# Will this change to a Trainium2 kernel pass its check?

The kernel runs 3 model parts in a row (falcon3, mt5d, qwen306) on the 8 cores of one Trainium2 chip. It is written with Tile and Bass and kept as a source tree under src/, which a build step joins into one file. The check builds it, runs it in the instruction-level simulator with the race detector on, and compares the outputs with a reference. The source before the change passes.

## The change

~~~diff
--- a/src/falcon3/plan.py
+++ b/src/falcon3/plan.py
@@ -1,5 +1,5 @@
 from src.common.arena import BF16, F32
-from src.common.stages import F_ATT, F_DOWN, F_FFN, F_FFN2, F_FRONT, F_WO, F_WO2, M_MID, M_OUT, M_QKV, M_SELF, Q_QKV
+from src.common.stages import F_ATT, F_DOWN, F_FFN, F_FFN2, F_FRONT, F_WO, F_WO2, M_CO, M_FFN, M_MID, M_OUT, M_QKV, M_SELF, Q_FFN, Q_OUT
 EARLY = (F_FRONT, F_FRONT)
 class Plan:
     def __init__(self, a):
@@ -12,16 +12,16 @@
         self.wo = A.take("f_wo", [128, 16, 256], BF16, (F_FRONT, F_WO2))
         B = a.region("B0"), a.region("B1")
         self.gate, self.up = ([r.take(f"f_{n}{g}", [128, 4, 1024], BF16, (F_FRONT, F_FFN)) for g in range(4)] for r, n in zip(B, ("gate", "up")))
-        self.down = a.region("C").take("f_down", [128, 8, 2048], BF16, (F_FFN, M_QKV))
+        self.down = a.region("C").take("f_down", [128, 8, 2048], BF16, (F_FFN, M_CO))
         E = a.region("E")
         self.mix_all = [E.take(f"f_mix_all{t}", [128, 8, 256], BF16, (F_ATT, F_WO2)) for t in range(2)]
         self.x1_all = [E.take(f"f_x1_all{t}", [128, 8, 256], BF16, (F_WO, F_FFN2)) for t in range(2)]
-        self.x1_own = E.take("f_x1_own", [128, 8, 64], BF16, (F_WO2, M_OUT))
+        self.x1_own = E.take("f_x1_own", [128, 8, 64], BF16, (F_WO2, Q_FFN))
         self.ssq_all = E.take("f_ssq_all", [8, 256], F32, (F_WO, F_FFN))
         self.part_in = [a.region(r, at).take(f"f_part_in{i}", [128, 8, n], BF16, live) for i, (r, at, n, live) in enumerate((
-            ("E", 0, 192, (F_DOWN, M_QKV)), ("A", 18, 320, (M_MID, M_OUT))))]
+            ("E", 0, 192, (F_DOWN, M_QKV)), ("A", 18, 320, (M_FFN, Q_FFN))))]
         self.part = [a.region("E", 8 + 3 * i).take(f"f_part{i}", [128, 8, n], BF16, (F_DOWN, last)) for i, (n, last) in enumerate((
-            (192, M_SELF), (320, M_OUT)))]
+            (192, M_SELF), (320, Q_FFN)))]
         self.junk = a.region("E", 8).take("f_junk", [128, 2048], BF16, EARLY)
         S = a.region("S", 0, 8)
         self.q, self.k, self.v = (S.take(f"f_{n}", [128, 2, 256], BF16, (F_FRONT, F_ATT)) for n in "qkv")
@@ -46,10 +46,10 @@
         self.p = [T.take(f"f_p{t}", [128, 256], BF16, (F_ATT, F_ATT)) for t in range(2)]
         self.pT = [T.take(f"f_pT{t}", [128, 2, 128], BF16, (F_ATT, F_ATT)) for t in range(2)]
         self.x_own = a.region("S", 19).take("f_x_own", [128, 2, 256], BF16, (F_FRONT, F_ATT))
-        self.hid = a.region("S", 0).take("f_hid", [128, 8, 256], BF16, (F_FFN, M_QKV))
+        self.hid = a.region("S", 0).take("f_hid", [128, 8, 256], BF16, (F_FFN, M_CO))
         self.act = [a.region("S", 4 + 3 * t).take(f"f_act{t}", [128, 256], F32, (F_FFN, F_FFN2)) for t in range(2)]
         self.glu = [a.region("S", 16 + 2 * t).take(f"f_glu{t}", [128, 2, 256], F32, (F_FFN, F_FFN2)) for t in range(2)]
         Y = a.region("S", 8, 5)
-        self.y0T = Y.take("f_y0T", [128, 16, 32], BF16, (F_DOWN, M_OUT))
-        self.y0r = Y.take("f_y0r", [32, 2048], BF16, (M_OUT, Q_QKV))
+        self.y0T = Y.take("f_y0T", [128, 16, 32], BF16, (F_DOWN, Q_OUT))
+        self.y0r = Y.take("f_y0r", [32, 2048], BF16, (M_OUT, Q_OUT))
 
--- a/src/mt5d/cross.py
+++ b/src/mt5d/cross.py
@@ -1,8 +1,7 @@
 from src.common import softmax
 from src.common.arena import BF16
 from src.common.kernel import X
-from src.common.warm import warm
-from src.mt5d import qkv
+from src.mt5d import memory, qkv
 from src.mt5d.config import GROUPS, SCALE
 def scores(k, g):
     p = k.m
@@ -36,14 +35,14 @@
     p.qk_in = qkv.factored(k, p.qk[:, 0:1, :], k.bank[6], 1, qkv.product(k, p.wcq, k.bank[6]))
     full = [scores(k, g) for g in range(3)]
     exp = [exps(k, g, full[g]) for g in range(3)]
-    warm(k, 7, 8)
+    memory.values(k, (6, 7), k.A, k.act.copy)
     rows = [softmax.divide(k, p.cp[g][:], p.small[:, 4 * g + 1:4 * g + 2], exp[g], p.small[:, 4 * g + 3:4 * g + 4], k.A if g == 1 else None)
             for g in range(3)]
     turns = []
     for g in range(3):
-        turns.append(turned(k, g, rows[g], turns[0] if g == 2 else None))
+        turns.append(turned(k, g, rows[g], turns[0] if g == 2 else p.cv_in))
     b = k.bank[0]
-    k.P.wait(exp[0])
+    k.P.wait(exp[0], p.cv_in)
     for g in range(3):
         k.P.wait(turns[g])
         for head, token, n, row in GROUPS[g]:
--- a/src/mt5d/load.py
+++ b/src/mt5d/load.py
@@ -8,8 +8,8 @@
     k.m.w_in[name] = [k.w.load(dst, dst[:].rearrange("p (c m) n -> p c (m n)", m=2), src)]
 def head_columns(k, name):
     dst = getattr(k.m, "w" + name)
-    src = k.ins["mt5d_w_" + name][:, ds(k.head * 128, 128)].rearrange("(c p m) n -> c p m n", p=128, m=2)
-    k.m.w_in["w" + name] = [k.w.load(dst, dst[:, 2 * c:2 * c + 2, :], src[c]) for c in range(3)]
+    src = k.ins["mt5d_w_" + name][:, ds(k.head * 128, 128)].rearrange("(c p m) n -> m p c n", p=128, m=2)
+    k.m.w_in["w" + name] = [k.w.load(dst, dst[:, m::2, :], src[m]) for m in range(2)]
 def head_rows(k, name):
     dst = getattr(k.m, "w" + name)
     k.m.w_in["w" + name] = [k.w.load(dst, dst[:], k.ins["mt5d_w_" + name][ds(k.head * 128, 128), :])]
@@ -19,10 +19,12 @@
     for n in ("ck", "cv"):
         dst = getattr(p, "w" + n)
         p.w_in["w" + n] = [k.w.load(dst, dst[:], ins["mt5d_w_" + n][:, ds(k.head * 128, 128)].rearrange("(p kt) n -> p kt n", kt=6))]
-def attention(k):
+def self_attention(k):
     for n in "qkv":
         head_columns(k, n)
+def cross_attention(k):
     head_rows(k, "o")
+    memory(k)
     head_columns(k, "cq")
     head_rows(k, "co")
 def ffn(k):
--- a/src/mt5d/memory.py
+++ b/src/mt5d/memory.py
@@ -1,34 +1,33 @@
 from src.common.arena import BF16
-BANKS = (6, 7, 0, 1, 2)
-def turn(k):
+def turn(k, banks):
     p, c = k.m, k.c
     p.memT_in = []
     k.P.wait(*p.w_in["mem"])
-    for t, bank in enumerate(BANKS):
+    for t, bank in enumerate(banks):
         b = k.bank[bank].bitcast(BF16)
         for j in range(6):
             full = k.pe.transpose(b[:, 128 * j:128 * j + 128], p.mem[:, t, j::6], c.ident[:])
         line, copy = (k.A, k.act.copy) if t % 2 else (k.V, k.dve.tensor_copy)
         line.wait(k.P.up(full))
         p.memT_in.append(line.up(copy(p.memT[:, :, 128 * t:128 * t + 128], b[:, 0:768].rearrange("p (j n) -> p j n", j=6))))
-def keys(k):
+def keys(k, banks):
     p = k.m
     k.P.wait(*p.memT_in, *p.w_in["wck"])
-    for bank, lo, hi, line, copy in ((3, 0, 512, k.V, k.dve.tensor_copy), (4, 512, 640, k.A, k.act.copy)):
+    for bank, lo, hi, line, copy in ((banks[0], 0, 512, k.V, k.dve.tensor_copy), (banks[1], 512, 640, k.A, k.act.copy)):
         b = k.bank[bank]
         for j in range(6):
             mm = k.pe.matmul(b[:, 0:hi - lo], p.wck[:, j, :], p.memT[:, j, lo:hi], start=j == 0, stop=j == 5)
         line.wait(k.P.up(mm))
         line.up(copy(p.ck[:, lo:hi], b[:, 0:hi - lo]))
-def values(k):
+def values(k, banks, line, copy):
     p = k.m
     k.P.wait(*p.memT_in, *p.w_in["wcv"])
-    for bank, lo, hi, line, copy in ((5, 0, 4, k.A, k.act.copy), (6, 4, 5, k.V, k.dve.tensor_copy)):
+    for bank, lo, hi in ((banks[0], 0, 4), (banks[1], 4, 5)):
         b = k.bank[bank]
         for t in range(lo, hi):
             for j in range(6):
                 mm = k.pe.matmul(b[:, 128 * (t - lo):128 * (t - lo) + 128], p.memT[:, j, 128 * t:128 * t + 128], p.wcv[:, j, :],
                                  start=t == lo and j == 0, stop=j == 5, skip_group_check=True)
         line.wait(k.P.up(mm))
-        line.up(copy(p.cv[:, lo:hi, :], b[:, 0:128 * (hi - lo)].rearrange("p (t n) -> p t n", n=128)))
+        p.cv_in = line.up(copy(p.cv[:, lo:hi, :], b[:, 0:128 * (hi - lo)].rearrange("p (t n) -> p t n", n=128)))
 
--- a/src/mt5d/plan.py
+++ b/src/mt5d/plan.py
@@ -1,11 +1,11 @@
 from src.common.arena import BF16, F32
-from src.common.stages import F_DOWN2, F_FFN2, F_FRONT, F_WO2, M_CO, M_CROSS, M_FFN, M_OUT, M_QKV, M_SELF, Q_ATT, Q_QKV
+from src.common.stages import F_DOWN, F_DOWN2, F_FFN2, F_FRONT, M_CO, M_CROSS, M_FFN, M_OUT, M_QKV, M_SELF, Q_ATT, Q_QKV
 class Plan:
     def __init__(self, a):
         self.w_in = {}
-        C = a.region("C")
-        self.mem = C.take("m_mem", [128, 5, 768], BF16, (F_FRONT, F_WO2))
-        self.memT = C.take("m_memT", [128, 6, 640], BF16, (F_FRONT, F_WO2))
+        A = a.region("A", 24, 15)
+        self.mem = A.take("m_mem", [128, 5, 768], BF16, (F_DOWN, M_CROSS))
+        self.memT = A.take("m_memT", [128, 6, 640], BF16, (F_DOWN, M_CROSS))
         D = a.region("D")
         for n in ("wck", "wcv", "wq", "wk", "wv", "wcq"):
             setattr(self, n, D.take("m_" + n, [128, 6, 128], BF16, (F_FRONT, M_CROSS)))
--- a/src/qwen306/load.py
+++ b/src/qwen306/load.py
@@ -18,4 +18,9 @@
         paired(k, n, "w_" + n[1:])
 def values(k, lo, hi):
     past(k, "v_past", "qwen306_v_past", lo, hi)
+def rest(k):
+    plain(k, "wo", "w_o")
+    paired(k, "gate", "w_gate")
+    paired(k, "up", "w_up")
+    plain(k, "down", "w_down")
 
--- a/src/qwen306/plan.py
+++ b/src/qwen306/plan.py
@@ -1,14 +1,14 @@
 from src.common.arena import BF16, F32
-from src.common.stages import F_FFN2, M_CO, M_SELF, Q_ATT, Q_FFN, Q_OUT, Q_QKV
+from src.common.stages import F_FFN2, M_CO, M_FFN, M_SELF, Q_ATT, Q_FFN, Q_OUT, Q_QKV
 class Plan:
     def __init__(self, a):
         self.w_in = {}
         B = a.region("B1")
         self.v_past = B.take("q_v_past", [128, 16, 4, 128], BF16, (F_FFN2 + 1, Q_ATT))
         self.k_rows = B.take("q_k_rows", [128, 16, 4, 128], BF16, (F_FFN2 + 1, Q_QKV))
-        self.kT = a.region("C", 16).take("q_kT", [128, 16, 512], BF16, (M_SELF, Q_ATT))
+        self.kT = a.region("C", 16).take("q_kT", [128, 16, 512], BF16, (M_FFN, Q_ATT))
         C = a.region("C")
-        self.gate, self.up = (C.take("q_" + n, [128, 8, 384], BF16, (M_SELF, Q_FFN)) for n in ("gate", "up"))
+        self.gate, self.up = (C.take("q_" + n, [128, 8, 384], BF16, (M_FFN, Q_FFN)) for n in ("gate", "up"))
         self.sum1 = a.region("X").take("q_sum1", [128, 8, 128], BF16, (M_CO, Q_OUT))
         self.sum2 = a.region("B0", 29.5).take("q_sum2", [128, 8, 128], BF16, (M_CO, Q_OUT))
         A = a.region("A")
@@ -42,7 +42,7 @@
         self.g = E.take("q_g", [128, 2, 48], F32, live)
         self.act = E.take("q_act", [128, 48], F32, live)
         self.hid = E.take("q_hid", [128, 3, 16], BF16, live)
-        S = a.region("S", 8, 5)
+        S = a.region("S", 13, 5)
         self.y2T = S.take("q_y2T", [128, 8, 16], BF16, (Q_FFN, Q_OUT))
         self.y2r = S.take("q_y2r", [16, 1024], BF16, (Q_FFN, Q_OUT))
 
--- a/src/schedule.py
+++ b/src/schedule.py
@@ -26,8 +26,8 @@
         load.qkv(k)
         k.sp_rank = k.sp.partition_id()
         k.head = k.sp_rank % m_config.ACTIVE
-        m_load.memory(k)
         load.wo(k)
+        load.gate_up(k, 0, "gate")
         k.c.make_rest(k)
         front.run(k, attention.start)
         warm(k, 7, 2)
@@ -38,26 +38,23 @@
     attention.send(k, 1)
     with Section(k):
         front.own_x(k)
-        memory.turn(k)
-        memory.keys(k)
+        warm(k, 4, 11)
     for t in range(2):
         with Section(k):
             if t == 0:
                 k.w.hold_sent(p.mix[1])
                 k.w.depth = 4
-                load.gate_up(k, 0, "gate")
+                load.gate_up(k, 0, "up")
             wo.run(k, t)
         wo.send(k, t)
     with Section(k):
         wo.squares(k)
         wo.residual(k)
-        memory.values(k)
-        warm(k, 4, 12)
+        warm(k, 4, 14)
     wo.send_squares(k)
     wo.send_residual(k)
     with Section(k):
         k.w.hold_sent(p.x1g[1])
-        load.gate_up(k, 0, "up")
         load.gate_up(k, 1)
         ffn.start(k, 0)
     with Section(k):
@@ -73,82 +70,77 @@
     p = k.m
     with Section(k):
         k.w.hold_sent(k.f.part[0])
-        m_load.attention(k)
+        m_load.self_attention(k)
         qkv.masks(k)
-        down.product(k, range(6, 13))
+        down.product(k, (6, 7))
     with Section(k):
         tables(k, LN_EXP)
         qkv.begin(k, reduce.add_up(k, 0, 4, k.V))
-        down.product(k, (13,))
+        down.product(k, (8,))
     qkv.send(k, p.h)
     with Section(k):
         p.norm.factors(k.bank[5])
-        down.product(k, (14, 15))
+        down.product(k, (9,))
     qkv.send_factors(k)
     with Section(k):
         k.w.hold_sent(p.h)
-        m_load.ffn(k)
-        q_load.front(k)
-        warm(k, 7, 6)
+        m_load.cross_attention(k)
+        down.product(k, (10, 11))
     with Section(k):
         m_attention.run(k)
         out.parts(k, "wo", (0, 1, 2))
     out.send(k)
     with Section(k):
         k.w.hold_sent(p.part)
-        q_load.plain(k, "wo", "w_o")
-        warm(k, 7, 10)
+        m_load.ffn(k)
+        memory.turn(k, (5, 6, 7, 0, 3))
     with Section(k):
         out.take(k, 4)
         p.norm.begin(p.x[:], "mt5d_g_c", p.x_in, p.h)
+        memory.keys(k, (1, 2))
     qkv.send(k, p.h)
     with Section(k):
         p.norm.factors(k.bank[5])
-        warm(k, 7, 8)
     qkv.send_factors(k)
-    down.send(k, 1)
     with Section(k):
         k.w.hold_sent(p.h)
         q_load.keys(k, 0, 8)
-        q_load.values(k, 0, 2)
+        q_load.front(k)
+        down.product(k, (12, 13))
+    with Section(k):
         cross.run(k)
         out.parts(k, "wco", (1, 2, 3))
     out.send(k)
     with Section(k):
         k.w.hold_sent(p.part)
-        q_load.values(k, 2, 4)
-        reduce.add_up(k, 1, 4, k.A)
-        k.turner.run(k, 8, (5, 6, 7))
+        q_load.values(k, 0, 6)
+        down.product(k, (14, 15))
     with Section(k):
-        out.take(k, 0)
+        out.take(k, 5)
         p.norm.begin(p.x[:], "mt5d_g_m", p.x_in)
-        p.norm.scaled(k.bank[2], p.hn[:], (3, 3))
+        k.turner.run(k, 3, (4, 6, 7))
+        p.norm.scaled(k.bank[2], p.hn[:], (3, 1))
     qkv.send(k, p.hn)
+    down.send(k, 1)
     with Section(k):
         tables(k, GELU)
         k.w.hold_sent(p.hn)
-        q_load.values(k, 4, 8)
-        q_load.plain(k, "down", "w_down")
-        reduce.rows(k, (4, 6))
-        k.turner.run(k, 4, (5, 7, 3))
+        q_load.values(k, 6, 8)
+        q_load.rest(k)
+        k.turner.run(k, 5, (5, 6, 7))
     with Section(k):
         m_ffn.run(k)
     m_ffn.send_next(k)
     out.send(k)
-    reduce.send(k)
 def qwen306(k):
     p = k.q
     with Section(k):
-        k.w.hold_sent(k.m.next)
-        q_load.paired(k, "gate", "w_gate")
-        q_load.paired(k, "up", "w_up")
         tables(k, LN_EXP)
         k.pool.memset(p.qrow[:], 0.0)
         k.pool.memset(p.sum2[:], 0.0)
         p.zeroed = k.G.up(k.pool.memset(p.qpad[:], 0.0))
         warm(k, 5, 2)
-        k.turner.run(k, 4, (0, 1, 2))
-        warm(k, 5, 5)
+        k.turner.run(k, 8, (0, 1, 2, 3))
     with Section(k):
         q_qkv.take_x(k, 4)
         warm(k, 7, 4)
@@ -161,10 +153,9 @@
         q_ffn.parts(k, p.wo, p.mix, 2, 2, p.part[0], p.mix_in, p.w_in["wo"])
     q_ffn.send(k, p.sum1, p.part[0])
     k.is_first = k.sp_rank == 0
-    reduce.store(k)
     with Section(k):
         m_reduce.run(k, (3, 4))
-        warm(k, 7, 4)
+        reduce.add_up(k, 1, 7, k.V)
     m_reduce.send(k)
     with Section(k):
         p.x_in = q_ffn.total(k, p.sum1, 5, p.x)
@@ -174,6 +165,8 @@
         tables(k, SILU)
     with Section(k):
         hid = q_ffn.hidden(k, factor, 0)
+        reduce.rows(k, (1, 4))
+    reduce.send(k)
     with Section(k):
         q_ffn.parts(k, p.down, p.hid, 3, 2, p.part[1], hid, p.w_in["down"])
         warm(k, 7, 8)
@@ -181,6 +174,7 @@
     with Section(k):
         y2 = q_ffn.total(k, p.sum2, 3, p.y2T)
         q_ffn.rows(k, y2, (5, 6))
+    reduce.store(k)
     m_reduce.store(k)
     q_ffn.store(k)
 def run(tc, ins, outs):
~~~

## Review

The diff moves the cross-attention value projection memory.values into src/mt5d/cross.py with banks 6 and 7 on the scalar-engine line k.A, and makes the PE wait on p.cv_in. This look at src/mt5d/cross.py is to find out which banks cross.run already uses, who reads bank 6 and 7, and which waits order those reads with the new writes.

~~~text
$ cat -n src/mt5d/cross.py | sed -n '1,62p'
1	from src.common import softmax
2	from src.common.arena import BF16
3	from src.common.kernel import X
4	from src.common.warm import warm
5	from src.mt5d import qkv
6	from src.mt5d.config import GROUPS, SCALE
7	def scores(k, g):
8	    p = k.m
9	    b = (k.bank[2 * g], k.bank[2 * g + 1])
10	    k.P.wait(p.qk_in)
11	    for head, token, n, row in GROUPS[g]:
12	        half = slice(64 * head, 64 * head + 64)
13	        for u, lo, hi in ((0, 0, 512), (1, 512, 640)):
14	            mm = k.pe.matmul(b[u][row:row + n, 0:hi - lo], p.qk[half, 0, token:token + n], p.ck[half, lo:hi], start=True, stop=True)
15	    return k.P.up(mm)
16	def exps(k, g, full):
17	    p = k.m
18	    b = (k.bank[2 * g], k.bank[2 * g + 1])
19	    m, r, m2, r2 = (p.small[:, 4 * g + i:4 * g + i + 1] for i in range(4))
20	    k.V.wait(full)
21	    k.dve.reduce_max(m, b[0][:], X)
22	    ready = softmax.shift(k, m, SCALE, k.V.up(k.dve.reduce_max(m2, b[1][:, 0:128], X)), m2)
23	    softmax.exps(k, p.cp[g][:, 0:512], b[0][:], m, SCALE, r, ready)
24	    return softmax.exps(k, p.cp[g][:, 512:640], b[1][:, 0:128], m, SCALE, r2, ready)
25	def turned(k, g, rows, free):
26	    p = k.m
27	    b = k.bank[6 + g % 2].bitcast(BF16)
28	    k.P.wait(rows, free)
29	    for t in range(5):
30	        full = k.pe.transpose(b[:, 128 * t:128 * t + 128], p.cp[g][:, 128 * t:128 * t + 128], k.c.ident[:])
31	    k.V.wait(k.P.up(full))
32	    return k.V.up(k.dve.tensor_copy(p.cpT[g][:], b[:, 0:640].rearrange("p (t n) -> p t n", t=5)))
33	def run(k):
34	    p = k.m
35	    k.P.wait(*p.w_in["wcq"])
36	    p.qk_in = qkv.factored(k, p.qk[:, 0:1, :], k.bank[6], 1, qkv.product(k, p.wcq, k.bank[6]))
37	    full = [scores(k, g) for g in range(3)]
38	    exp = [exps(k, g, full[g]) for g in range(3)]
39	    warm(k, 7, 8)
40	    rows = [softmax.divide(k, p.cp[g][:], p.small[:, 4 * g + 1:4 * g + 2], exp[g], p.small[:, 4 * g + 3:4 * g + 4], k.A if g == 1 else None)
41	            for g in range(3)]
42	    turns = []
43	    for g in range(3):
44	        turns.append(turned(k, g, rows[g], turns[0] if g == 2 else None))
45	    b = k.bank[0]
46	    k.P.wait(exp[0])
47	    for g in range(3):
48	        k.P.wait(turns[g])
49	        for head, token, n, row in GROUPS[g]:
50	            for t in range(5):
51	                mm = k.pe.matmul(b[64 * head:64 * head + 64, token:token + n], p.cv[:, t, 64 * head:64 * head + 64],
52	                                 p.cpT[g][:, t, row:row + n], start=t == 0, stop=t == 4, skip_group_check=True)
53	    k.A.wait(k.P.up(mm))
54	    p.mix_in = k.A.up(k.act.copy(p.mix[:], b[:, 0:192]))
~~~

In src/mt5d/cross.py bank 6 serves qkv.factored before line 37, and turned uses banks 6 and 7 after it; line 10 of scores shows p.qk_in is awaited, and p.ck is read at line 14 without a local wait. Which files define the line objects with wait and up, Section, hold_sent, warm, Arena take and region, and which stage names and their order exist?

~~~text
$ grep -rnE '^class |def (wait|up|hold_sent|take|region|warm|load|run|product|send|send_next|add_up|rows|store|turned|factored|shift|__enter__|__exit__)\b|[FMQ]_[A-Z0-9]+.* = range' src/common
src/common/stages.py:1:F_FRONT, F_ATT, F_WO, F_WO2, F_FFN, F_FFN2, F_DOWN, F_DOWN2 = range(8)
src/common/stages.py:2:M_QKV, M_SELF, M_MID, M_CROSS, M_CO, M_FFN, M_OUT = range(8, 15)
src/common/stages.py:3:Q_QKV, Q_ATT, Q_WO, Q_FFN, Q_OUT = range(15, 20)
src/common/warm.py:1:def warm(k, bank, count):
src/common/arena.py:11:class Arena:
src/common/arena.py:29:    def region(self, name, at=0.0, size=None):
src/common/arena.py:35:class Region:
src/common/arena.py:38:    def take(self, name, shape, dtype, live):
src/common/lines.py:1:class Counter:
src/common/lines.py:5:    def up(self, ins, by=1, line=None):
src/common/lines.py:13:class Line(Counter):
src/common/lines.py:17:    def up(self, ins):
src/common/lines.py:23:    def wait(self, *marks):
src/common/lines.py:32:class Engine:
src/common/lines.py:44:class Section:
src/common/lines.py:47:    def __enter__(self):
src/common/lines.py:64:    def __exit__(self, *exc):
src/common/stream.py:3:class Stream:
src/common/stream.py:8:    def load(self, tensor, dst, src):
src/common/stream.py:21:    def hold_sent(self, tensor):
src/common/stream.py:29:class Batch:
src/common/stream.py:32:    def load(self, tensor, dst, src):
src/common/consts.py:16:class Consts:
src/common/consts.py:43:    def load(self, k):
src/common/exchange.py:10:class Exchange:
src/common/exchange.py:16:    def send(self, dst, src, late, **pattern):
src/common/softmax.py:2:def shift(k, m, scale, after, other=None):
src/common/norms.py:15:class Columns:
src/common/kernel.py:10:class Kernel:
~~~

The diff moves calls between the sections of src/schedule.py. This look at the unchanged source is to find out what each section up to line 80 holds, and which sends stand between them.

~~~text
$ cat -n src/schedule.py | sed -n '1,80p'
1	from src.common.consts import Consts
2	from src.common.exchange import Exchange
3	from src.common.kernel import Kernel
4	from src.common.lines import Section
5	from src.common.norms import Columns
6	from src.common.warm import warm
7	from src.falcon3 import attention, down, ffn, front, load, plan, reduce, wo
8	from src.mt5d import attention as m_attention, config as m_config, cross, ffn as m_ffn, load as m_load, memory, out, plan as m_plan, qkv, reduce as m_reduce
9	from src.qwen306 import attention as q_attention, cache, config as q_config, ffn as q_ffn, load as q_load, plan as q_plan, qkv as q_qkv
10	LN_EXP, SILU, GELU = "natural_log_exp_and_others", "silu_and_others", "gelu_apprx_tanh_and_others"
11	def tables(k, name):
12	    k.act.preload_act_table_set(name)
13	def falcon3(k):
14	    p = k.f
15	    with Section(k):
16	        tables(k, LN_EXP)
17	        k.w.depth = 6
18	        load.x(k)
19	        k.c.make(k)
20	        load.gain(k)
21	        load.turn_rows(k)
22	        k.c.load(k)
23	        k.rank = k.pool.partition_id()
24	        load.own_x(k)
25	        k.c.load_core(k)
26	        load.qkv(k)
27	        k.sp_rank = k.sp.partition_id()
28	        k.head = k.sp_rank % m_config.ACTIVE
29	        m_load.memory(k)
30	        load.wo(k)
31	        k.c.make_rest(k)
32	        front.run(k, attention.start)
33	        warm(k, 7, 2)
34	        attention.first(k)
35	    attention.send(k, 0)
36	    with Section(k):
37	        attention.second(k)
38	    attention.send(k, 1)
39	    with Section(k):
40	        front.own_x(k)
41	        memory.turn(k)
42	        memory.keys(k)
43	    for t in range(2):
44	        with Section(k):
45	            if t == 0:
46	                k.w.hold_sent(p.mix[1])
47	                k.w.depth = 4
48	                load.gate_up(k, 0, "gate")
49	            wo.run(k, t)
50	        wo.send(k, t)
51	    with Section(k):
52	        wo.squares(k)
53	        wo.residual(k)
54	        memory.values(k)
55	        warm(k, 4, 12)
56	    wo.send_squares(k)
57	    wo.send_residual(k)
58	    with Section(k):
59	        k.w.hold_sent(p.x1g[1])
60	        load.gate_up(k, 0, "up")
61	        load.gate_up(k, 1)
62	        ffn.start(k, 0)
63	    with Section(k):
64	        ffn.start(k, 1)
65	        for group in (2, 3):
66	            load.gate_up(k, group)
67	        load.down(k)
68	        ffn.finish(k, lambda: tables(k, SILU))
69	        down.first(k)
70	        down.product(k, (4, 5))
71	    down.send(k, 0)
72	def mt5d(k):
73	    p = k.m
74	    with Section(k):
75	        k.w.hold_sent(k.f.part[0])
76	        m_load.attention(k)
77	        qkv.masks(k)
78	        down.product(k, range(6, 13))
79	    with Section(k):
80	        tables(k, LN_EXP)
~~~

The grep put the stage order at src/common/stages.py:1-3 and the line, engine and section classes at src/common/lines.py. Since memory.values now fills p.cv_in inside cross.run, the question is whether a wait survives a section boundary, how marks from two lines are kept, and whether a Section orders the engines.

~~~text
$ cat -n src/common/lines.py | sed -n '1,76p'
1	class Counter:
2	    def __init__(self, k, name):
3	        self.k, self.sem, self.n, self.base, self.clocks = k, k.tc.alloc_semaphore(name), 0, 0, {}
4	        k.counters.append(self)
5	    def up(self, ins, by=1, line=None):
6	        ins.then_inc(self.sem, by)
7	        self.n += by
8	        self.clocks[self.n] = dict(line.seen)
9	        return self, self.n
10	def implies(mark, other):
11	    (who, n), (c, m) = mark, other
12	    return n >= m if who is c else who.clocks[n].get(c, 0) >= m
13	class Line(Counter):
14	    def __init__(self, k, eng, name):
15	        super().__init__(k, name)
16	        self.eng, self.seen, self.name, self.open = eng, {}, name, set()
17	    def up(self, ins):
18	        mark = super().up(ins, 1, self)
19	        for touched in self.open:
20	            self.k.section.touch(mark, *touched)
21	        self.open = set()
22	        return mark
23	    def wait(self, *marks):
24	        for m in marks:
25	            if m is None:
26	                continue
27	            who, n = m
28	            if n > who.base and n > self.seen.get(who, 0):
29	                self.eng.wait_ge(who.sem, n - who.base)
30	                for c, v in (*who.clocks[n].items(), (who, n)):
31	                    self.seen[c] = max(v, self.seen.get(c, 0))
32	class Engine:
33	    def __init__(self, line):
34	        self.line = line
35	    def __getattr__(self, name):
36	        method, line = getattr(self.line.eng, name), self.line
37	        def call(*args, **kw):
38	            named = (("out" if i == 0 else "", a) for i, a in enumerate(args))
39	            for key, a in (*named, *kw.items()):
40	                if hasattr(a, "tensor"):
41	                    line.open.add((a.tensor.name, key in ("out", "accum_out")))
42	            return method(*args, **kw)
43	        return call
44	class Section:
45	    def __init__(self, k):
46	        self.k, self.done, self.last = k, {}, {}
47	    def __enter__(self):
48	        for c in self.k.counters:
49	            c.base = c.n
50	        self.body = self.k.tc.tile_critical(done=self.done)
51	        self.body.__enter__()
52	        self.k.section = self
53	        return self
54	    def touch(self, mark, name, writes):
55	        who, n = mark
56	        self.last.setdefault((name, writes), {})[who] = n
57	    def marks(self, name):
58	        found = dict(self.last.get((name, True), {}))
59	        if not (found and name in self.k.arena.constants):
60	            for who, n in self.last.get((name, False), {}).items():
61	                found[who] = max(n, found.get(who, 0))
62	        found = list(found.items())
63	        return [m for m in found if not any(implies(o, m) for o in found if o is not m)]
64	    def __exit__(self, *exc):
65	        if exc[0] is None:
66	            for c in self.k.counters:
67	                if c.n > c.base:
68	                    self.done[c.sem, c.n - c.base] = []
69	                assert not getattr(c, "open", None), f"{c.name}: no mark behind the uses of {c.open}"
70	            for name in dict.fromkeys(name for name, _ in self.last):
71	                for who, n in self.marks(name):
72	                    self.done.setdefault((who.sem, n - who.base), []).append(self.k.arena.tensors[name][:])
73	        self.k.section = None
74	        return self.body.__exit__(*exc)
~~~

The grep put Stream.load and hold_sent at src/common/stream.py:8 and 21, and the diff moves several loads around those holds. Which queue carries the weight loads, what does a load wait for, and how deep may it run ahead?

~~~text
$ cat -n src/common/stream.py | sed -n '1,40p'
1	from src.common.lines import Counter
2	DEPTH = 6
3	class Stream:
4	    def __init__(self, k):
5	        self.k, self.line = k, k.S
6	        self.slots = [Counter(k, f"w{i}") for i in range(DEPTH)]
7	        self.depth, self.marks, self.held = 4, [], []
8	    def load(self, tensor, dst, src):
9	        slot = self.slots[len(self.marks) % DEPTH]
10	        self.line.wait((slot, slot.n))
11	        if len(self.marks) >= self.depth:
12	            self.line.wait(self.marks[-self.depth])
13	        mark = slot.up(self.line.eng.dma_start(out=dst, in_=src), 16, self.line)
14	        self.marks.append(mark)
15	        for touched in ((tensor.name, True), *self.held):
16	            self.k.section.touch(mark, *touched)
17	        self.held = []
18	        return mark
19	    def hold(self, *marks):
20	        self.line.wait(*marks)
21	    def hold_sent(self, tensor):
22	        sp = self.line.eng
23	        sp.clobber_nop([sp.lower_ap(tensor[:])])
24	        self.held.append((tensor.name, True))
25	    def hold_for(self, *tensors):
26	        sp = self.line.eng
27	        sp.keepalive_nop([sp.lower_ap(t[:]) for t in tensors])
28	        self.held += [(t.name, False) for t in tensors]
29	class Batch:
30	    def __init__(self, k, name, line):
31	        self.k, self.count, self.tensors, self.line = k, Counter(k, name), set(), line
32	    def load(self, tensor, dst, src):
33	        self.count.up(self.line.eng.dma_start(out=dst, in_=src), 16, self.line)
34	        self.tensors.add(tensor.name)
35	    def close(self):
36	        mark = (self.count, self.count.n)
37	        for name in self.tensors:
38	            self.k.section.touch(mark, name, True)
39	        return mark
~~~

The grep put the Arena at src/common/arena.py:11-38, and the diff changes the region, offset or stages of f_part_in1, m_mem, m_memT, q_y2T and q_kT. Does take check overlaps against live ranges, and how does it place tiles of one region with an offset given?

~~~text
$ cat -n src/common/arena.py | sed -n '1,60p'
1	from concourse import mybir
2	KIB = 1024
3	REGIONS = {"K": 7, "A": 48, "B0": 32, "B1": 32, "C": 32, "D": 15, "E": 18, "S": 21, "X": 2.5}
4	F32, BF16 = mybir.dt.float32, mybir.dt.bfloat16
5	SIZE = {F32: 4, BF16: 2}
6	def row_bytes(shape, dtype):
7	    size = SIZE[dtype]
8	    for n in shape[1:]:
9	        size *= n
10	    return size
11	class Arena:
12	    def __init__(self, nc):
13	        self.nc, self.total = nc, int(sum(REGIONS.values()) * KIB)
14	        self.base = -(-nc._sbuf_addr_for_side(None) // 32) * 32
15	        self.slab = nc.alloc_sbuf_tensor("slab", [128, self.total], mybir.dt.uint8)
16	        self.taken, self.constants = [], set()
17	        self.bank = [nc.alloc_psum_tensor(f"bank{i}", [128, 512], F32) for i in range(8)]
18	        self.tensors = {b.name: b for b in self.bank}
19	    def place(self, name, shape, dtype, at, live):
20	        end = at + row_bytes(shape, dtype)
21	        assert at % 32 == 0 and end <= self.total, (name, at, end)
22	        for other, lo, hi, span in self.taken:
23	            apart = at >= hi or end <= lo or live[0] > span[1] or span[0] > live[1]
24	            assert apart, f"{name} {at}..{end} {live} meets {other} {lo}..{hi} {span}"
25	        self.taken.append((name, at, end, live))
26	        t = self.nc.alloc_sbuf_tensor_at(name, list(shape), dtype, offset=self.base + at)
27	        self.tensors[t.name] = t
28	        return t
29	    def region(self, name, at=0.0, size=None):
30	        names = list(REGIONS)
31	        start = int(sum(REGIONS[n] for n in names[:names.index(name)]) * KIB)
32	        end = start + int(REGIONS[name] * KIB)
33	        at = start + int(at * KIB)
34	        return Region(self, at, end if size is None else at + int(size * KIB))
35	class Region:
36	    def __init__(self, arena, at, end):
37	        self.arena, self.at, self.end = arena, at, end
38	    def take(self, name, shape, dtype, live):
39	        t = self.arena.place(name, shape, dtype, self.at, live)
40	        self.at += -(-row_bytes(shape, dtype) // 32) * 32
41	        assert self.at <= self.end, f"{name}: region over by {self.at - self.end}"
42	        return t
~~~

lines.py:28 drops marks at or below the base, Stream.load waits its slot and the depth, and Arena.place asserts on each overlap of bytes and stages. PSUM banks within one section rest on manual waits. From the moved reduce.add_up and reduce.rows calls: which banks do these falcon3 functions use, and which sends and lines surround them?

~~~text
$ grep -rnE 'bank|def |part_in|y0T|y0r|\.send\(|\.wait\(' src/falcon3/reduce.py
4:def add_up(k, i, bank, line):
7:    n, b = 32 * (hi - lo), k.bank[bank]
9:    line.wait(added(k, b, lambda s: p.part_in[i][:, s, :], n, x1))
11:    return line.up(copy(p.y0T[:, lo:hi, :], b[:, 0:n].rearrange("p (i n) -> p i n", n=32)))
12:def rows(k, banks):
15:        b = k.bank[banks[h]].bitcast(BF16)
17:            full = k.pe.transpose(b[0:32, 128 * j:128 * j + 128], p.y0T[:, 8 * h + j, :], c.ident[:])
19:        dst = p.y0r[:, 1024 * h:1024 * h + 1024].rearrange("p (c n m) -> p c m n", c=4, m=2)
21:        line.wait(k.P.up(full))
23:def send(k):
24:    k.x.to_first(k.y0_all[:, :], lambda r: k.y0_all[32 * r:32 * r + 32, :], k.f.y0r[:])
25:def store(k):
~~~

The diff spreads the down.product calls of mt5d over six sections, one or two tiles each, and puts down.product(k, (9,)) beside p.norm.factors(k.bank[5]). Which bank does each index of down.product take, which line copies it out, and how does down.send(k, 1) name its source and destination?

~~~text
$ cat -n src/falcon3/down.py | sed -n '1,60p'
1	from src.common.tokens import pairs
2	from src.falcon3.config import MT5
3	def move(k, i, b, full):
4	    p = k.f
5	    line, copy = (k.V, k.dve.tensor_copy) if i % 2 else (k.A, k.act.copy)
6	    line.wait(full)
7	    part, first = (p.part[0], 0) if i < MT5 else (p.part[1], MT5)
8	    for at, n in ((0, 24), (24, 8)):
9	        src = b[:, 8 * at:8 * at + 8 * n].rearrange("p (s n) -> p s n", s=8)
10	        to = 32 * (i - first) + at
11	        last = copy(part[:, :, to:to + n], src)
12	    p.bank_free[i % 4] = line.up(last)
13	def matmul(k, i, j):
14	    p = k.f
15	    k.P.wait(p.hid_in[j], p.down_in[j])
16	    return k.pe.matmul(k.bank[i % 4][:, 0:256], p.down[:, j, pairs(i)], p.hid[:, j, :], start=j == 0, stop=j == 7)
17	def first(k):
18	    p = k.f
19	    k.P.wait(*(p.bank_free[i] for i in range(4)))
20	    for j in range(8):
21	        for i in range(4):
22	            mm = matmul(k, i, j)
23	            if j == 7:
24	                move(k, i, k.bank[i], k.P.up(mm))
25	def product(k, tiles):
26	    p = k.f
27	    for i in tiles:
28	        k.P.wait(p.bank_free[i % 4])
29	        for j in range(8):
30	            mm = matmul(k, i, j)
31	        p.tile_in[i] = k.P.up(mm)
32	        move(k, i, k.bank[i % 4], p.tile_in[i])
33	def send(k, i):
34	    k.x.scatter(k.f.part_in[i][:], k.f.part[i][:], "R p S f -> S p R f")
~~~

Arena.place asserts on declared stages, and the diff puts m_mem and m_memT at A 24 to 39 KiB and ends f_down and f_hid at M_CO. Which mt5d tiles share regions A, C, S and E with them and for which stages?

~~~text
$ cat -n src/mt5d/plan.py | sed -n '1,60p'
1	from src.common.arena import BF16, F32
2	from src.common.stages import F_DOWN2, F_FFN2, F_FRONT, F_WO2, M_CO, M_CROSS, M_FFN, M_OUT, M_QKV, M_SELF, Q_ATT, Q_QKV
3	class Plan:
4	    def __init__(self, a):
5	        self.w_in = {}
6	        C = a.region("C")
7	        self.mem = C.take("m_mem", [128, 5, 768], BF16, (F_FRONT, F_WO2))
8	        self.memT = C.take("m_memT", [128, 6, 640], BF16, (F_FRONT, F_WO2))
9	        D = a.region("D")
10	        for n in ("wck", "wcv", "wq", "wk", "wv", "wcq"):
11	            setattr(self, n, D.take("m_" + n, [128, 6, 128], BF16, (F_FRONT, M_CROSS)))
12	        for n in ("wo", "wco"):
13	            setattr(self, n, D.take("m_" + n, [128, 768], BF16, (F_FRONT, M_CO)))
14	        self.ck = D.take("m_ck", [128, 640], BF16, (F_FRONT, M_CROSS))
15	        self.cv = D.take("m_cv", [128, 5, 128], BF16, (F_FRONT, M_CROSS))
16	        B = a.region("B0")
17	        self.gate = B.take("m_gate", [128, 6, 256], BF16, (F_FFN2, M_FFN))
18	        self.up = B.take("m_up", [128, 6, 256], BF16, (F_FFN2, M_FFN))
19	        self.down = B.take("m_down", [128, 2, 768], BF16, (F_FFN2, M_FFN))
20	        self.h_all = B.take("m_h_all", [128, 8, 144], BF16, (M_QKV, M_FFN))
21	        self.r_all = B.take("m_r_all", [128, 8, 24], F32, (M_QKV, M_CROSS))
22	        self.part_in = B.take("m_part_in", [128, 8, 144], BF16, (M_SELF, Q_ATT))
23	        self.next_in = B.take("m_next_in", [128, 8, 96], BF16, (M_FFN, Q_QKV))
24	        self.part = B.take("m_part", [128, 8, 6, 24], BF16, (M_SELF, Q_ATT))
25	        self.next = B.take("m_next", [128, 6, 16], BF16, (M_FFN, Q_ATT))
26	        self.hid = B.take("m_hid", [128, 2, 192], BF16, (M_FFN, M_FFN))
27	        self.g = [B.take(f"m_g{i}", [128, 192], F32, (M_FFN, M_FFN)) for i in range(2)]
28	        self.y1T = B.take("m_y1T", [128, 6, 24], BF16, (M_OUT, Q_ATT))
29	        self.y1r = B.take("m_y1r", [24, 768], BF16, (M_OUT, Q_ATT))
30	        S = a.region("S", 4, 4)
31	        live = (F_DOWN2, Q_ATT)
32	        self.x = S.take("m_x", [128, 6, 24], F32, live)
33	        self.h = S.take("m_h", [128, 6, 24], BF16, live)
34	        self.hn = S.take("m_hn", [128, 6, 24], BF16, live)
35	        self.hg = S.take("m_hg", [128, 6, 24], F32, live)
36	        self.sq = S.take("m_sq", [128, 6, 24], BF16, live)
37	        self.r = S.take("m_r", [128, 24], F32, live)
38	        self.small = S.take("m_small", [128, 16], F32, live)
39	        self.qk = S.take("m_qk", [128, 2, 192], BF16, live)
40	        self.mix = S.take("m_mix", [128, 192], BF16, live)
41	        S = a.region("S", 13, 8)
42	        self.vT = S.take("m_vT", [128, 192], BF16, (M_QKV, M_SELF))
43	        self.v = S.take("m_v", [96, 2, 128], BF16, (M_QKV, M_SELF))
44	        self.tok = S.take("m_tok", [128, 3], F32, (F_DOWN2, M_SELF))
45	        self.mask = [S.take(f"m_mask{g}", [128, 192], BF16, (F_DOWN2, M_SELF)) for g in range(3)]
46	        self.p = [S.take(f"m_p{g}", [128, 192], BF16, (M_SELF, M_SELF)) for g in range(3)]
47	        self.pT = [S.take(f"m_pT{g}", [96, 2, 128], BF16, (M_SELF, M_SELF)) for g in range(3)]
48	        S = a.region("S", 13, 8)
49	        self.cp = [S.take(f"m_cp{g}", [128, 640], BF16, (M_CROSS, M_CROSS)) for g in range(3)]
50	        self.cpT = [S.take(f"m_cpT{g}", [128, 5, 128], BF16, (M_CROSS, M_CROSS)) for g in range(3)]
~~~

src/falcon3/down.py:15-32 shows bank i % 4 with bank_free waits, reduce.py:7-21 takes the banks given, and mt5d/plan.py places m_cp at S 13 for M_CROSS. The moved q_y2T at S 13 and f_part_in1 at A 18 until Q_FFN need the qwen306 side. Which q tiles lie in A, C, E and S, and for which stages?

~~~text
$ cat -n src/qwen306/plan.py | sed -n '1,50p'
1	from src.common.arena import BF16, F32
2	from src.common.stages import F_FFN2, M_CO, M_SELF, Q_ATT, Q_FFN, Q_OUT, Q_QKV
3	class Plan:
4	    def __init__(self, a):
5	        self.w_in = {}
6	        B = a.region("B1")
7	        self.v_past = B.take("q_v_past", [128, 16, 4, 128], BF16, (F_FFN2 + 1, Q_ATT))
8	        self.k_rows = B.take("q_k_rows", [128, 16, 4, 128], BF16, (F_FFN2 + 1, Q_QKV))
9	        self.kT = a.region("C", 16).take("q_kT", [128, 16, 512], BF16, (M_SELF, Q_ATT))
10	        C = a.region("C")
11	        self.gate, self.up = (C.take("q_" + n, [128, 8, 384], BF16, (M_SELF, Q_FFN)) for n in ("gate", "up"))
12	        self.sum1 = a.region("X").take("q_sum1", [128, 8, 128], BF16, (M_CO, Q_OUT))
13	        self.sum2 = a.region("B0", 29.5).take("q_sum2", [128, 8, 128], BF16, (M_CO, Q_OUT))
14	        A = a.region("A")
15	        late = (M_SELF, Q_OUT)
16	        self.wq = A.take("q_wq", [128, 8, 256], BF16, late)
17	        self.wk = A.take("q_wk", [128, 8, 128], BF16, late)
18	        self.wv = A.take("q_wv", [128, 8, 128], BF16, late)
19	        self.wo = A.take("q_wo", [128, 2, 1024], BF16, late)
20	        self.down = A.take("q_down", [128, 3, 1024], BF16, late)
21	        E = a.region("E", 0, 8)
22	        live = (M_CO, Q_OUT)
23	        self.qpad = E.take("q_qpad", [128, 16, 32], BF16, live)
24	        self.qrow = E.take("q_qrow", [128, 4, 32], BF16, live)
25	        self.x = E.take("q_x", [128, 8, 16], F32, live)
26	        self.x0 = E.take("q_x0", [128, 8, 16], BF16, live)
27	        self.h = E.take("q_h", [128, 8, 16], BF16, live)
28	        self.hg = E.take("q_hg", [128, 8, 16], F32, live)
29	        self.sq = E.take("q_sq", [128, 8, 16], BF16, live)
30	        self.r = E.take("q_r", [128, 16], F32, live)
31	        self.col = E.take("q_col", [16, 1], F32, live)
32	        self.u, self.usq, self.ur, self.t = (E.take("q_" + n, [128, 48], F32, live) for n in ("u", "usq", "ur", "t"))
33	        self.q = E.take("q_q", [128, 16, 2], BF16, live)
34	        self.k = E.take("q_k", [128, 16], BF16, live)
35	        self.v = E.take("q_v", [16, 128], BF16, live)
36	        self.s2 = E.take("q_s2", [128, 16], F32, live)
37	        self.small = E.take("q_small", [128, 8], F32, live)
38	        self.p = E.take("q_p", [128, 528], BF16, live)
39	        self.pT = E.take("q_pT", [128, 5, 32], BF16, live)
40	        self.mix = E.take("q_mix", [128, 2, 16], BF16, live)
41	        self.part = [E.take(f"q_part{i}", [128, 128], BF16, live) for i in range(2)]
42	        self.g = E.take("q_g", [128, 2, 48], F32, live)
43	        self.act = E.take("q_act", [128, 48], F32, live)
44	        self.hid = E.take("q_hid", [128, 3, 16], BF16, live)
45	        S = a.region("S", 8, 5)
46	        self.y2T = S.take("q_y2T", [128, 8, 16], BF16, (Q_FFN, Q_OUT))
47	        self.y2r = S.take("q_y2r", [16, 1024], BF16, (Q_FFN, Q_OUT))
~~~

qwen306/plan.py ends region A at 18 KiB (4+2+2+4+6), so f_part_in1 at 18 to 23 KiB and m_mem from 24 KiB stay clear of it, and E is held to 8 KiB. Open are bank clashes inside sections: own_x against warm bank 4, q_ffn.hidden against reduce.rows (1, 4), m_reduce.run against bank 7. Which functions index k.bank with 1, 4, 7 or an expression?

~~~text
$ grep -rnE 'k\.bank\[([147]|[^0-9]|[0-9] )|def (hidden|factored|own_x|scaled|added)\(' src
src/qwen306/attention.py:7:    b, n = k.bank[6], k.bank[7]
src/qwen306/attention.py:40:    o = k.bank[1]
src/qwen306/ffn.py:5:    b = k.bank[bank]
src/qwen306/ffn.py:13:    b = k.bank[bank]
src/qwen306/ffn.py:16:def hidden(k, factor, bank):
src/qwen306/ffn.py:18:    b = k.bank[bank]
src/qwen306/ffn.py:32:        b = k.bank[banks[h]].bitcast(BF16)
src/qwen306/cache.py:10:            ps = k.bank[bank].bitcast(BF16)
src/qwen306/qkv.py:6:    b = k.bank[bank]
src/qwen306/qkv.py:17:    mark = p.norm.sums(k.bank[sums], column=True)
src/qwen306/qkv.py:20:    p.s_in = k.V.up(k.dve.tensor_scalar(p.r[:], k.bank[sums][:, 0:16], scale / DIM, scale * EPS, ALU.mult, ALU.add))
src/qwen306/qkv.py:22:    k.A.wait(k.A.up(k.act.activation(p.col[:], k.bank[sums][0:16, 64:65], ACT.Ln, bias=c.eps[0:16, :], scale=1.0 / DIM)))
src/qwen306/qkv.py:33:    b, n, r = k.bank[2], k.bank[4], k.bank[5]
src/common/products.py:10:def added(k, bank, parts, width, last=None):
src/common/warm.py:4:        mm = k.pe.matmul(k.bank[bank][:], k.c.zero[:, 0:128], k.c.zero[:], start=True, stop=True)
src/common/norms.py:46:    def scaled(self, bank, out, warming):
src/mt5d/reduce.py:6:    b = k.bank[banks[0]]
src/mt5d/reduce.py:9:    b = k.bank[banks[1]].bitcast(BF16)
src/mt5d/cross.py:9:    b = (k.bank[2 * g], k.bank[2 * g + 1])
src/mt5d/cross.py:18:    b = (k.bank[2 * g], k.bank[2 * g + 1])
src/mt5d/cross.py:27:    b = k.bank[6 + g % 2].bitcast(BF16)
src/mt5d/memory.py:8:        b = k.bank[bank].bitcast(BF16)
src/mt5d/memory.py:18:        b = k.bank[bank]
src/mt5d/memory.py:27:        b = k.bank[bank]
src/mt5d/attention.py:8:    b = k.bank[3 + g]
src/mt5d/attention.py:16:    rows = k.bank[3 + g][:, 0:192]
src/mt5d/attention.py:23:    b = k.bank[g].bitcast(BF16)
src/mt5d/attention.py:38:    b = k.bank[7]
src/mt5d/ffn.py:3:def hidden(k, m):
src/mt5d/ffn.py:5:    b = (k.bank[2 * m], k.bank[2 * m + 1])
src/mt5d/ffn.py:20:        b = k.bank[4 + u]
src/mt5d/qkv.py:28:def factored(k, out, b, n, full):
src/mt5d/qkv.py:37:    p.vT_in = factored(k, p.vT[:].unsqueeze(1), k.bank[1], 1, product(k, p.wv, k.bank[1]))
src/mt5d/out.py:9:        b = k.bank[bank]
src/mt5d/out.py:25:    k.V.wait(added(k, k.bank[bank], lambda s: p.part_in[:, s, :], 144), p.x_in)
src/mt5d/out.py:26:    p.x_in = k.V.up(k.dve.tensor_tensor(p.x[:], k.bank[bank][:, 0:144].rearrange("p (i n) -> p i n", i=6), p.x[:], ALU.add))
src/falcon3/down.py:16:    return k.pe.matmul(k.bank[i % 4][:, 0:256], p.down[:, j, pairs(i)], p.hid[:, j, :], start=j == 0, stop=j == 7)
src/falcon3/down.py:24:                move(k, i, k.bank[i], k.P.up(mm))
src/falcon3/down.py:32:        move(k, i, k.bank[i % 4], p.tile_in[i])
src/falcon3/reduce.py:7:    n, b = 32 * (hi - lo), k.bank[bank]
(55 lines in all)
~~~

The grep shows hidden with one bank parameter (qwen306/ffn.py:16-18), m_reduce with its two banks, added with its given bank; the falcon3 front lines were cut off. Open is the section with take bank 5, turner banks 4, 6, 7 and scaled(k.bank[2], p.hn[:], (3, 1)). From src/common/norms.py:46: is the pair warming a bank and a count, and which banks do begin, factors and scaled write?

~~~text
$ cat -n src/common/norms.py | sed -n '12,66p'
12	    mm = k.P.up(k.pe.matmul(bank[:, 0:128], c.ones_f[:], diag[:, t, :], start=True, stop=True))
13	    k.A.wait(mm)
14	    return k.A.up(k.act.copy(out, bank[:, 0:128]))
15	class Columns:
16	    def __init__(self, k, tiles, tokens, dim, sq, gained, factor):
17	        self.k, self.tiles, self.tokens, self.dim = k, tiles, tokens, dim
18	        self.sq, self.gained, self.factor, self.read = sq, gained, factor, None
19	    def begin(self, x, gain, after, out=None):
20	        k = self.k
21	        r = self.tiles // 2
22	        out = self.gained if out is None else out
23	        k.V.wait(after)
24	        wide = k.c.col(gain).unsqueeze(3).to_broadcast([128, r, 2, self.tokens])
25	        split = "p (r m) n -> p r m n"
26	        self.ready = k.V.up(k.dve.tensor_tensor(out[:].rearrange(split, m=2), x.rearrange(split, m=2), wide, ALU.mult))
27	        k.A.wait(after, self.read)
28	        self.squares = k.A.up(k.act.activation(self.sq[:], x, ACT.Square))
29	    def sums(self, bank, column=None):
30	        k, n = self.k, self.tokens
31	        k.P.wait(self.squares)
32	        for i in range(self.tiles):
33	            mm = k.pe.matmul(bank[:, 0:n], k.c.ones[:], self.sq[:, i, :], start=i == 0, stop=i == self.tiles - 1)
34	        if column is not None:
35	            for i in range(self.tiles):
36	                mm = k.pe.matmul(bank[0:n, 64:65], self.sq[:, i, :], k.c.ones[:, 0:1], start=False, stop=i == self.tiles - 1, skip_group_check=True)
37	        self.read = k.P.up(mm)
38	        return self.read
39	    def factors(self, bank, column=None):
40	        k, n = self.k, self.tokens
41	        mark = self.sums(bank, column)
42	        done = rsqrt(k, self.factor[:], bank[:, 0:n], self.dim, mark)
43	        if column is not None:
44	            done = rsqrt(k, column, bank[0:n, 64:65], self.dim, mark)
45	        return done
46	    def scaled(self, bank, out, warming):
47	        k = self.k
48	        warm(k, *warming)
49	        factor = self.factors(bank)
50	        m = out.shape[2]
51	        k.V.wait(factor, self.ready)
52	        wide = self.factor[:, 0:m].unsqueeze(1).to_broadcast([128, self.tiles, m])
53	        return k.V.up(k.dve.tensor_tensor(out, self.gained[:, :, 0:m], wide, ALU.mult))
~~~

norms.py:46-53 shows that warming is a bank and a count, so that section uses banks 5, 4, 6, 7, 2 and 3 apart from each other. The lines read show no firing hazard. Still open are the unseen exchange code, the cut-off front banks, the unseen lines of falcon3/plan.py and the interleaved loads.

## Verdict

1. The change moves the memory projection into the mt5d part, spreads down.product, delays part 1, and regroups loads.
2. Values: formerly memory.values stood in an earlier section, beside wo.squares, wo.residual and warm. Now the matmuls follow scores, which await p.qk_in (cross.py:10), so bank 6 is likely free (factored's body was not read). Turns 0 and 1 await p.cv_in, turn 2 awaits turns[0], and the product awaits p.cv_in. Both copies are on one line, so the last mark covers both.
3. Marks of earlier sections drop out (lines.py:28); Section.__exit__ hands the touched tensors to tile_critical instead, which likely orders memT, ck and wcv.
4. Bytes: q tiles in A end at 18 KiB (4+2+2+4+6), f_part_in1 takes 18 to 23, mem and memT take 24 to 39. q tiles in E are held to 8; f_part1 begins at 11. q_y2T at S 13 follows m_cp, which ends at M_CROSS. f_down ends at M_CO, before q_kT and q gate. Unseen rows of falcon3/plan.py remain open; Arena.place would refuse.
5. Banks: product uses i % 4 with bank_free. The section with take 5 also has turner 4, 6, 7, sums 2 and warming 3, since warming is bank and count (norms.py:46-48). hidden 0 meets rows 1, 4; m_reduce 3, 4 meets add_up 7.
6. Open: exchange order of the delayed sends, front's banks against warm 4, interleaved head_columns loads. Each likely holds.

Forecast: passes.

## The check

~~~text
tile_stack_falcon3_mt5d_qwen306.py: 41 modules, 1693 lines
Relative error of output 0 in the simulator: 4.502e-03
Relative error of output 1 in the simulator: 7.272e-03
Relative error of output 2 in the simulator: 7.487e-03
1 passed
~~~

## What the pass rests on

The check passed with errors of 4.502e-03, 7.272e-03 and 7.487e-03, so the forecast held without showing why. A candidate is the p.cv_in wait before turned, as the values copies read banks 6 and 7 on k.A. From cross.py:40: on which line does softmax.divide run for g of 0, and could that mark already imply the copy?

~~~text
$ cat -n src/common/softmax.py | sed -n '1,40p'
1	from src.common.kernel import ACT, ALU
2	def shift(k, m, scale, after, other=None):
3	    k.V.wait(after)
4	    if other is None:
5	        return k.V.up(k.dve.tensor_scalar(m, m, -scale, None, ALU.mult))
6	    return k.V.up(k.dve.tensor_scalar(m, m, other, -scale, ALU.max, ALU.mult))
7	def exps(k, out, rows, m, scale, total, after):
8	    k.A.wait(after)
9	    return k.A.up(k.act.activation(out, rows, ACT.Exp, bias=m, scale=scale, accum_out=total))
10	def divide(k, rows, total, after, other=None, line=None):
11	    k.V.wait(after)
12	    if other is not None:
13	        k.V.wait(k.V.up(k.dve.tensor_tensor(total, total, other, ALU.add)))
14	    inverse = k.V.up(k.dve.reciprocal(total, total))
15	    if line is k.A:
16	        k.A.wait(inverse)
17	        return k.A.up(k.act.activation(rows, rows, ACT.Copy, scale=total))
18	    k.V.wait(inverse)
19	    return k.V.up(k.dve.tensor_scalar(rows, rows, total, None, ALU.mult))
~~~

The same candidate depends on the changed file as it now stands, since both the turned call and the product carry p.cv_in. What are the exact lines of run in src/mt5d/cross.py, and in which order do the values, the divisions and the turns follow?

~~~text
$ cat -n src/mt5d/cross.py | sed -n '24,54p'
24	def turned(k, g, rows, free):
25	    p = k.m
26	    b = k.bank[6 + g % 2].bitcast(BF16)
27	    k.P.wait(rows, free)
28	    for t in range(5):
29	        full = k.pe.transpose(b[:, 128 * t:128 * t + 128], p.cp[g][:, 128 * t:128 * t + 128], k.c.ident[:])
30	    k.V.wait(k.P.up(full))
31	    return k.V.up(k.dve.tensor_copy(p.cpT[g][:], b[:, 0:640].rearrange("p (t n) -> p t n", t=5)))
32	def run(k):
33	    p = k.m
34	    k.P.wait(*p.w_in["wcq"])
35	    p.qk_in = qkv.factored(k, p.qk[:, 0:1, :], k.bank[6], 1, qkv.product(k, p.wcq, k.bank[6]))
36	    full = [scores(k, g) for g in range(3)]
37	    exp = [exps(k, g, full[g]) for g in range(3)]
38	    memory.values(k, (6, 7), k.A, k.act.copy)
39	    rows = [softmax.divide(k, p.cp[g][:], p.small[:, 4 * g + 1:4 * g + 2], exp[g], p.small[:, 4 * g + 3:4 * g + 4], k.A if g == 1 else None)
40	            for g in range(3)]
41	    turns = []
42	    for g in range(3):
43	        turns.append(turned(k, g, rows[g], turns[0] if g == 2 else p.cv_in))
44	    b = k.bank[0]
45	    k.P.wait(exp[0], p.cv_in)
46	    for g in range(3):
47	        k.P.wait(turns[g])
48	        for head, token, n, row in GROUPS[g]:
49	            for t in range(5):
50	                mm = k.pe.matmul(b[64 * head:64 * head + 64, token:token + n], p.cv[:, t, 64 * head:64 * head + 64],
51	                                 p.cpT[g][:, t, row:row + n], start=t == 0, stop=t == 4, skip_group_check=True)
52	    k.A.wait(k.P.up(mm))
53	    p.mix_in = k.A.up(k.act.copy(p.mix[:], b[:, 0:192]))
~~~

softmax.py:10-19 shows that divide without a line argument ends in a mark of k.V after waiting exp[0], so for g of 0 it does not imply the later k.A copies of values; for g of 1 the mark is on k.A and does. Does turned(0) then overwrite bank 6 unordered once cross.py:43 loses p.cv_in?

At cross.py:43 p.cv_in holds the PE transposes of turned(0) into bank 6 until the k.A copy has taken memory.values out of bank 6. rows[0] is a k.V mark that waits for exp[0], which precedes that copy on k.A, so it cannot stand in. rows[1] is a k.A mark after both copies, so bank 7 and p.cv stay guarded. Without the wait, the transposes and the copy of bank 6 have no order, and the race detector should report the write against the read.

~~~diff
--- a/src/mt5d/cross.py
+++ b/src/mt5d/cross.py
@@ -40,7 +40,7 @@
             for g in range(3)]
     turns = []
     for g in range(3):
-        turns.append(turned(k, g, rows[g], turns[0] if g == 2 else p.cv_in))
+        turns.append(turned(k, g, rows[g], turns[0] if g == 2 else None))
     b = k.bank[0]
     k.P.wait(exp[0], p.cv_in)
     for g in range(3):
~~~

The build should pass, and the simulator should stop in a data race on bank6 between the PE transpose of turned(0) and the copy in memory.values; a conflicting-read message on bank6 is the less likely outcome.

~~~text
tile_stack_falcon3_mt5d_qwen306.py: 41 modules, 1693 lines
E   concourse.bass_interp.WorkerRaceCondition: Worker process crashed during simulation: 1 (exit code 1), 2 (exit code 1), 3 (exit code 1), 4 (exit code 1), 5 (exit code 1), 6 (exit code 1), 7 (exit code 1), 8 (exit code 1)
E   Worker 1 raised bass_rust.PsumBankConflict: PSUM bank conflict (core 0): Activation READ(bank6) and the earlier PE WRITE(bank6) both use PSUM bank 6, partitions 0-31, and nothing orders them: the earlier instruction is PE instruction #1052 and engine Activation is only synchronized with PE instructions through #1041. Two engines may not access one 2048-byte PSUM bank within the same 32-partition quadrant at the same time, reads included and whether or not their bytes overlap (here partitions 0-127 on PE and 0-127 on Activation): the bank is one single-ported RAM per partition and the hardware does not arbitrate. On trn2 the NEFF runs to completion and NRT reports TRAINIUM_NC_ERROR_TYPE_PSUM_COLLISION (NRT_EXEC_COMPLETED_WITH_ERR, code 1004), a colliding read can return corrupted data and a colliding Activation or DVE write is mostly dropped; measured for every pairing of a PE write, an Activation read or write and a DVE read or write in one block, clean across quadrants and across banks. Order the two with a semaphore wait, or put them on different banks. (neuron-cc's scheduler f
E   Prior Instruction I-2131 :  PE Matmult out=[dt.bfloat16@bank6_set+512:[[1024, 128], [1, 128]]] in=[dt.bfloat16@timed_kernel/c_ident_96_set:[[128, 128], [1, 128]], dt.bfloat16@timed_kernel/m_cp0_219_set+512:[[640, 128], [1, 128]]] start_tensor_calc=True stop_tensor_calc=True is_transpose=True tile_size=(128, 128) tile_position=(0, 0)  update:S[pe]++1 layer=timed_kernel
E   Current Instruction I-2099 : ACT TensorCopy wait:S[pe]>=89 out=[dt.bfloat16@timed_kernel/m_cv_183_set:[[640, 128], [1, 512]]] in=[dt.float32@bank6_set:[[512, 128], [1, 512]]]  update:S[act]++1 layer=timed_kernel
E   Prior WRITE AP: PhysicalAccessPattern(ap=[[1024, 128], [1, 128]], offset=512, dtype=dt.bfloat16, dynamic_ap_info=None, memref='bank6', memsetref='bank6_set', shape_register=None, bass_ap=None)
E   Current READ AP: PhysicalAccessPattern(ap=[[512, 128], [1, 512]], offset=0, dtype=dt.float32, dynamic_ap_info=None, memref='bank6', memsetref='bank6_set', shape_register=None, bass_ap=None)
E   Prior Instruction Traceback:
E     File "test_sim_stack_falcon3_mt5d_qwen306.py", line 1161, in test_tile_stack_falcon3_mt5d_qwen306
E       _rtest()
E     File "test_sim_stack_falcon3_mt5d_qwen306.py", line 867, in test_tile_stack_falcon3_mt5d_qwen306
E       _ret = tile_stack_falcon3_mt5d_qwen306_kernel(tc, ins, outs)
E     File "src/main.py:6, in tile_stack_falcon3_mt5d_qwen306_kernel
E       schedule__run(tc, ins, outs)
E     File "src/schedule.py:192, in schedule__run
E       schedule__mt5d(k)
E     File "src/schedule.py:111, in schedule__mt5d
E       mt5d_cross__run(k)
E     File "src/mt5d/cross.py:43, in mt5d_cross__run
E       turns.append(mt5d_cross__turned(k, g, rows[g], turns[0] if g == 2 else None))
E     File "src/mt5d/cross.py:29, in mt5d_cross__turned
E       full = k.pe.transpose(b[:, 128 * t:128 * t + 128], p.cp[g][:, 128 * t:128 * t + 128], k.c.ident[:])
E     File "src/common/lines.py:42, in call
E       return method(*args, **kw)
E   Current Instruction Traceback:
E     File "test_sim_stack_falcon3_mt5d_qwen306.py", line 1161, in test_tile_stack_falcon3_mt5d_qwen306
E       _rtest()
E     File "test_sim_stack_falcon3_mt5d_qwen306.py", line 867, in test_tile_stack_falcon3_mt5d_qwen306
E       _ret = tile_stack_falcon3_mt5d_qwen306_kernel(tc, ins, outs)
E     File "src/main.py:6, in tile_stack_falcon3_mt5d_qwen306_kernel
E       schedule__run(tc, ins, outs)
E     File "src/schedule.py:192, in schedule__run
E       schedule__mt5d(k)
E     File "src/schedule.py:111, in schedule__mt5d
E       mt5d_cross__run(k)
E     File "src/mt5d/cross.py:38, in mt5d_cross__run
E       mt5d_memory__values(k, (6, 7), k.A, k.act.copy)
E     File "src/mt5d/memory.py:32, in mt5d_memory__values
E       p.cv_in = line.up(copy(p.cv[:, lo:hi, :], b[:, 0:128 * (hi - lo)].rearrange("p (t n) -> p t n", n=128)))
E     File "src/common/lines.py:42, in call
E       return method(*args, **kw)
E   (The other workers' errors are in this exception's `raised`, and on stderr.)
1 failed
~~~

## Why

In src/mt5d/cross.py the change calls memory.values in the section of turned, and both use banks 6 and 7. The k.A copies in memory.values read these banks and end in the mark p.cv_in, which turned(0) awaits before its PE transposes write bank 6. rows[0] is a k.V mark that waits for exp[0], and exp[0] precedes those copies on k.A. With p.cv_in taken out of line 43, worker 1 raised PsumBankConflict between a transpose of turned(0) and the copy out of bank 6. The runs isolate only this wait; the moved loads, sends and tiles were not varied.

With memory.values in the section of turned(0), awaiting rows[0] alone there failed and awaiting p.cv_in too held, while with memory.values in an earlier section rows[0] alone held.

Read before the verdict: src/mt5d/cross.py:1-62, src/schedule.py:1-80, src/common/lines.py:1-76, src/common/stream.py:1-40, src/common/arena.py:1-60, src/falcon3/down.py:1-60, src/mt5d/plan.py:1-60, src/qwen306/plan.py:1-50, src/common/norms.py:12-66.
